# Will this change to a Trainium2 kernel pass its check?

The kernel runs 3 model parts in a row (pythia, gemma, granited) on the 8 cores of one Trainium2 chip. It is written with Tile and Bass and kept as a source tree under src/, which a build step joins into one file. The check builds it, runs it in the instruction-level simulator with the race detector on, and compares the outputs with a reference. The source before the change passes.

## The change

~~~diff
--- a/src/gemma/down.py
+++ b/src/gemma/down.py
@@ -2,15 +2,19 @@
 from src.common.exchange import open_block, row_halves
 from src.common.handover import store
 from src.common.matmul import accumulate
+from src.common.order import run
 from src.common.vector import add_scaled, times
 from src.gemma.config import COLS, D, NG, NT
 from src.gemma.consts import row_gain
 from src.gemma.oproj import my_share, scale, share
 from src.gemma.plan import allocate_down
 ORDER = [(r, g, j) for some in (range(6), (6, 7)) for g in range(NG) for r in some for j in range(3)]
-def product(k, t):
-    z = k.bank("down", [P, COLS])
-    accumulate(k.nc, z[:], [(k.hid[t, g][:, r, j, :], k.w_down[9 * r + 3 * g + j]) for r, g, j in ORDER])
+def product(k, t, beside):
+    z, half = k.bank("down", [P, COLS]), len(ORDER) // 2
+    pairs = [(k.hid[t, g][:, r, j, :], k.w_down[9 * r + 3 * g + j]) for r, g, j in ORDER]
+    accumulate(k.nc, z[:], pairs[:half], last=False)
+    run(beside, 1)
+    accumulate(k.nc, z[:], pairs[half:], first=False)
     my_share(k, t, "z", z[:])
     k.last_part = times(k.nc, k.zg[t % 2][:], z[:], k.g_m2[:])
 def finish(k, t):
@@ -24,18 +28,19 @@
     store(k, k.nc.sync, slice(P * t, P * t + P), slice(0, D), k.out_rows[t][:].rearrange("p r c -> p (r c)"))
 def next_rows(k):
     return k.out_rows[0][0:32].rearrange("p r c -> p (r c)")[:, 0:2048]
-def down(k):
+def down(k, beside):
     allocate_down(k)
     k.map.free("xs")
     k.g_m2 = row_gain(k, k.map.tile("xs", "g_m2", [P, COLS], F32), 1)
     k.ex_out = open_block(k, "gemma_out", [k.rows["z"], *k.out_rows], 2 * NT, 6)
     for t in range(NT):
-        product(k, t)
+        product(k, t, beside if t else iter(()))
         share(k, t, "z")
         if t:
             finish(k, t - 1)
         else:
             k.ex_hid.settle()
+        run(beside, 1)
         yield
 def finish_last(k):
     finish(k, NT - 1)
--- a/src/granited/attention.py
+++ b/src/granited/attention.py
@@ -89,8 +89,8 @@
     v, s, t = k.nc.vector, k.nc.scalar, k.nc.tensor
     qkv, r = projections(k, l, xt, gain, wkv, beside_norm)
     s_ps = scores(k)
+    vx = new_values(k, qkv, r)
     beside_scores()
-    vx = new_values(k, qkv, r)
     bias, sums, pn, tot, rinv, pr = (small(k, name, 1) for name in ("bias", "sums", "pn", "tot", "rinv", "pr"))
     row_shift(k.nc, bias[:], s_ps[:, :, 0:129])
     p = act(k, "p", [128, 2, 128])
--- a/src/granited/layers.py
+++ b/src/granited/layers.py
@@ -14,10 +14,15 @@
     build_patterns(k)
     zero_backgrounds(k)
 def prepare(k):
+    constants(k)
     k.gains = transpose_rows(k, k.gain_rows[:], "const", "gains")
-    key_blocks(k, 0, BLOCKS)
+    yield
     build_rotations(k)
     build_late(k)
+    yield
+    for block in BLOCKS:
+        key_blocks(k, 0, [block])
+        yield
 def take_input(k, x):
     own_columns(k, k.own[:], x, OWN)
     k.xt = transpose_rows(k, x, "xt", "xt_in")
--- a/src/schedule.py
+++ b/src/schedule.py
@@ -10,7 +10,7 @@
 from src.granited import plan as granited_plan
 from src.granited.config import LAYERS
 from src.granited.consts import load_small
-from src.granited.layers import behind_attention, constants, first_attention, layer, prepare, take_input
+from src.granited.layers import behind_attention, first_attention, layer, prepare, take_input
 from src.pythia import loads as pythia_loads
 from src.pythia import plan as pythia_plan
 from src.pythia.down import down as pythia_down
@@ -56,23 +56,23 @@
     k.loads, k.keys_relay = granited_loads.batches(k), Relay(k, "keys", ("pe", "dve", "act"))
     load_small(k)
     later_groups(g)
-    tiles = down(g)
+    steps = prepare(k)
+    tiles = down(g, steps)
     run(tiles, 1)
     k.loads.advance(g.last_part)
-    constants(k)
     run(tiles, 1)
     k.loads.advance(g.last_part)
     store_tile(g, 0)
     run(tiles, 1)
     k.loads.advance(g.last_part)
     store_tile(g, 1)
-    prepare(k)
     run(tiles)
+    run(steps)
     k.loads.advance(g.last_part)
     take_input(k, next_rows(g))
     mix = first_attention(k, lambda: finish_last(g))
+    behind_attention(k, 0, mix)
     g.ex_out.settle()
-    behind_attention(k, 0, mix)
     return k
 def schedule(program, ins, outs):
     p = pythia_stages(program, ins["pythia"], outs[0])
~~~

## Review

The change interleaves the prepare steps of src/granited/layers.py with the gemma down tiles. This read of src/granited/layers.py is to show what the split steps call. Which helpers do prepare, constants, first_attention and behind_attention use?

~~~text
$ cat -n src/granited/layers.py | sed -n '1,75p'
1	from src.common.base import ACTF
2	from src.common.exchange import open_block
3	from src.common.handover import own_columns
4	from src.granited.attention import attention
5	from src.granited.config import LAYERS, OWN
6	from src.granited.consts import (
7	    build_early, build_late, build_patterns, build_rotations, gain_tile, transpose_rows, zero_backgrounds,
8	)
9	from src.granited.keys import BLOCKS, join_kv, key_blocks
10	from src.granited.mlp import down, mlp
11	from src.granited.residual import add_and_gather, finish, open_output, project_out, transpose_own
12	def constants(k):
13	    build_early(k)
14	    build_patterns(k)
15	    zero_backgrounds(k)
16	def prepare(k):
17	    k.gains = transpose_rows(k, k.gain_rows[:], "const", "gains")
18	    key_blocks(k, 0, BLOCKS)
19	    build_rotations(k)
20	    build_late(k)
21	def take_input(k, x):
22	    own_columns(k, k.own[:], x, OWN)
23	    k.xt = transpose_rows(k, x, "xt", "xt_in")
24	    k.gain_a = gain_tile(k, "g_a", 0)
25	def first_attention(k, beside_scores):
26	    k.ex = open_block(k, "granited", list(k.recv.values()), 4 * LAYERS - 1, 2)
27	    k.nc.scalar.preload_act_table(ACTF.Sqrt)
28	    mg = attention(k, 0, k.xt, k.gain_a, None, lambda: join_kv(k, 0), beside_scores)
29	    k.xr = transpose_own(k)
30	    return mg
31	def layer(k, l):
32	    gain = gain_tile(k, "g_a", l)
33	    wkv = join_kv(k, l)
34	    behind_attention(k, l, attention(k, l, k.xt, gain, wkv))
35	def behind_attention(k, l, mg):
36	    gain = gain_tile(k, "g_m", l)
37	    ps = project_out(k, l, mg)
38	    k.xr = add_and_gather(k, ps, k.xr, k.recv["xm", l % 2])
39	    if l == LAYERS - 1:
40	        open_output(k)
41	    hg = mlp(k, l, k.recv["xm", l % 2], gain)
42	    if l + 1 < LAYERS:
43	        key_blocks(k, l + 1, BLOCKS[:2])
44	    ps = down(k, l, hg)
45	    if l + 1 < LAYERS:
46	        k.xt = k.recv["xa", l % 2]
47	        k.xr = add_and_gather(k, ps, k.xr, k.xt)
48	        key_blocks(k, l + 1, BLOCKS[2:])
49	    else:
50	        finish(k, ps, k.xr)
~~~

The schedule puts the granited loads between the down tiles by k.loads.advance. This read of src/granited/loads.py is to show which weights each advance fetches. Which batch brings the key cache?

~~~text
$ cat -n src/granited/loads.py | sed -n '1,80p'
1	from functools import partial
2	from src.common.stream import Batches, Load, whole
3	from src.granited.config import E, HID, KCH, LAYERS, OWN
4	from src.granited.plan import place
5	PLAN = (3, 2, 2, 2, 2, 1, 3, 2, 3, 1, 4, 1, 4, 1, 1, 1)
6	def tile(k, name, layer, shape):
7	    out = k.streamed[name, layer] = k.map.turn(place(name, layer), name, [128] + shape, n=1)
8	    return out
9	def of(k, layer, *names):
10	    return [k.streamed[name, layer] for name in names]
11	def rows(k, name, l):
12	    return k.ins[name][l].rearrange("(p c) n -> p c n", c=KCH)
13	def wq(k, l):
14	    return [whole(tile(k, "wq", l, [KCH, 256]), rows(k, "w_q", l))]
15	def wkv(k, l):
16	    return [whole(tile(k, name, l, [KCH, E]), rows(k, "w_" + name[1], l)) for name in ("wk", "wv")]
17	def kc(k, l):
18	    src = k.ins["k_past"][l].rearrange("b o (q s) e -> (b o q) s e", q=4)
19	    out = tile(k, "kc", l, [64 * E])
20	    return [Load([out], [(out[:].rearrange("p (s e) -> p s e", e=E), src)])]
21	def vc(k, l):
22	    src = k.ins["v_past"][l].rearrange("(b1 b2) o (p c) e -> (b2 o p) b1 (c e)", b2=2, c=4)
23	    return [whole(tile(k, "vc", l, [16, 4 * E]), src)]
24	def wo(k, l):
25	    return [whole(tile(k, "wo", l, [KCH, OWN]), k.ins["w_o"][l].rearrange("(c p) n -> p c n", p=128))]
26	def wgu(k, l, quarter):
27	    out, chunks = tile(k, f"wgu{quarter}", l, [2, 4, HID]), slice(4 * quarter, 4 * quarter + 4)
28	    return [Load([out], [(out[:, i], rows(k, name, l)[:, chunks, :]) for i, name in enumerate(("w_gate", "w_up"))])]
29	def wd(k, l, a):
30	    src = k.ins["w_down"][l].rearrange("(a p c) n -> a p c n", a=2, c=KCH)
31	    return [whole(tile(k, f"wd{a}", l, [KCH, OWN]), src[a])]
32	def batches(k):
33	    units = [partial(kc, k, 0)]
34	    for l in range(LAYERS):
35	        units += [partial(load, k, l) for load in (wq, wkv, vc, wo)]
36	        units += [partial(wgu, k, l, quarter) for quarter in range(4)]
37	        units += [partial(wd, k, l, a) for a in range(2)]
38	        units += [partial(kc, k, l + 1)] * (l + 1 < LAYERS)
39	    return Batches(k.stream, "granited", units, PLAN)
~~~

The schedule moves constants into the first prepare step. This read of src/granited/plan.py is to show the memory plan of the granited stage. In which regions do its tiles lie, and which names does it reserve?

~~~text
$ cat -n src/granited/plan.py | sed -n '1,80p'
1	from src.common.arena import Map
2	from src.common.base import F32
3	from src.common.layer import Layer
4	from src.granited.config import BATCH, D, KCH, KT_PITCH, LAYERS, OWN
5	def place(name, layer):
6	    n = layer % 2
7	    fixed = {"wk": "q0", "wv": "q0", "vc": "v1" if layer else "v0"}
8	    two = {"wq": "q%d", "kc": "k%d", "wo": "o%d", "wd0": "d%d0", "wd1": "d%d1"}
9	    two.update({"wgu0": "gu%d0", "wgu1": "gu%d0", "wgu2": "gu%d1", "wgu3": "gu%d1"})
10	    return fixed[name] if name in fixed else two[name] % n
11	def begin(program, ins, out):
12	    k = Layer(program, Map(program.arena, "granited"), ins, out)
13	    m, c, k.streamed = k.map, {}, {}
14	    k.gain_rows = m.tile("gain_rows", "gain_rows", [2 * LAYERS, D])
15	    for name, shape in (
16	        ("kt", [BATCH, KT_PITCH]), ("angles", [2, 32]), ("mask", [BATCH]), ("ones", [128]),
17	        ("rot_q0", [128]), ("rot_q1", [128]), ("rot_k", [128]),
18	        ("qx", [BATCH * 32 + 32]), ("ptx", [4, 16 * 32 + 32]), ("keep", [2, 64]),
19	        ("swap", [2, 2, 32]), ("full", [128]), ("rep_m", [4, BATCH]),
20	    ):
21	        c[name] = m.tile("const", name, [128] + shape)
22	    c["wide"], c["one"] = m.tile("const", "wide", [1, 2, 4, 32]), m.tile("const", "one", [1, 1])
23	    c["cs"] = m.tile("const", "cos_sin", [128, 2], F32)
24	    k.own = m.tile("const", "x_own", [BATCH, OWN])
25	    k.const = c
26	    k.recv = {}
27	    for name, region, shape in (
28	        ("mg", "recv", [8, 2 * BATCH]), ("xm", "xm", [KCH, BATCH]), ("hg", "recv", [2, KCH * BATCH]),
29	        ("xa", "recv2", [KCH, BATCH]),
30	    ):
31	        for l in range(2):
32	            k.recv[name, l] = m.tile(region, f"{name}_{l}", [128] + shape)
33	    return k
~~~

Batches follow PLAN, kc of layer 0 first; gain_rows is a tile of its own, and constants lie in region const. This read of src/granited/keys.py is to show what key_blocks does per block. Does splitting BLOCKS into single-block calls change banks, relay counts or order?

~~~text
$ cat -n src/granited/keys.py | sed -n '1,70p'
1	from src.common.base import BF16
2	from src.common.matmul import copy, transposes
3	from src.common.relay import bank_pipeline
4	from src.granited.config import E, KCH
5	from src.granited.loads import of
6	BLOCKS = ((0, 0), (0, 1), (1, 0), (1, 1))
7	ENGINES = ("dve", "act")
8	def key_blocks(k, layer, blocks):
9	    nc, kt, ident = k.nc, k.const["kt"], k.consts.ident
10	    (kc,) = of(k, layer, "kc")
11	    banks = [k.bank("kt", [128, 8, 128], BF16) for _ in range(min(2, len(blocks)))]
12	    def fill(ps, t, h):
13	        at = [128 * (2 * (8 * t + j) + h) for j in range(8)]
14	        return transposes(nc, [ps[:, j, :] for j in range(8)], [kc[:, a : a + 128] for a in at], ident[:])
15	    def empty(ps, t, h):
16	        dst = kt[:, :, 64 * h : 64 * h + 64].rearrange("p b (q u) -> p b q u", q=4)[:, :, :, 8 * t : 8 * t + 8]
17	        return copy(nc, ENGINES[h], dst, ps[:].rearrange("p u (b q) -> p b q u", q=4))
18	    steps = []
19	    for n, (t, h) in enumerate(blocks):
20	        last = all(other != h for _, other in blocks[n + 1 :])
21	        steps.append((
22	            lambda ps, t=t, h=h: fill(ps, t, h), ENGINES[h], lambda ps, t=t, h=h: empty(ps, t, h), [kt] * last,
23	        ))
24	    bank_pipeline(k.keys_relay, "key_blocks", steps, banks, [kc, ident])
25	def join_kv(k, layer):
26	    wk, wv = of(k, layer, "wk", "wv")
27	    t = k.map.turn("kv1" if layer else "kv0", "wkv", [128, KCH, 2 * E], n=1)
28	    k.nc.scalar.copy(t[:, :, 0:E], wk[:])
29	    k.nc.gpsimd.tensor_copy(t[:, :, E:], wv[:])
30	    return t
~~~

The plan does not show the addresses of the regions. This read of src/common/arena.py is to show how Map places, frees and turns tiles.

~~~text
$ cat -n src/common/arena.py | sed -n '1,80p'
1	from src.common.base import BF16, BYTES, F32
2	from src.common.plan import ALIGN, BANKS, REGIONS, check
3	BANK_BYTES = 2048
4	def tile_bytes(shape, dtype):
5	    size = BYTES[dtype]
6	    for n in shape[1:]:
7	        size *= n
8	    return (size + ALIGN - 1) // ALIGN * ALIGN
9	def by_slice(steps, tiles):
10	    return [(tile, i) for (a, b), tile in zip(steps, tiles) for i in range(b - a)]
11	class Arena:
12	    def __init__(self, sbuf, psum):
13	        check()
14	        self.sbuf, self.psum, self.made = sbuf, psum, 0
15	    def bank(self, n, shape, dtype=F32, name="ps"):
16	        self.made += 1
17	        return self.psum.tile(list(shape), dtype, name=f"{name}_{self.made}", offset=n * BANK_BYTES)
18	class Map:
19	    def __init__(self, arena, layer):
20	        self.arena, self.regions, self.banks = arena, REGIONS[layer], BANKS.get(layer, {})
21	        self.used, self.turns = dict.fromkeys(self.regions, 0), {}
22	        self.calls = dict.fromkeys(self.banks, 0)
23	    def _reserve(self, region, name, size):
24	        start, room = self.regions[region]
25	        at = self.used[region]
26	        assert at + size <= room, (region, name, at, size, room)
27	        self.used[region] = at + size
28	        return start + at
29	    def tile(self, region, name, shape, dtype=BF16):
30	        at = self._reserve(region, name, tile_bytes(shape, dtype))
31	        return self.arena.sbuf.tile(list(shape), dtype, name=name, offset=at)
32	    def tiles(self, region, name, n, shape, dtype=BF16):
33	        return [self.tile(region, f"{name}{i}", shape, dtype) for i in range(n)]
34	    def turn(self, region, name, shape, dtype=BF16, n=2):
35	        size = tile_bytes(shape, dtype)
36	        if (region, name) not in self.turns:
37	            self.turns[region, name] = [self._reserve(region, name, n * size), size, 0]
38	        at, room, count = ring = self.turns[region, name]
39	        assert size <= room, (region, name, size, room)
40	        ring[2] += 1
41	        return self.arena.sbuf.tile(list(shape), dtype, name=name, offset=at + count % n * room)
42	    def free(self, *regions):
43	        for region in regions:
44	            self.used[region] = 0
45	            for key in [k for k in self.turns if k[0] == region]:
46	                del self.turns[key]
47	    def bank(self, use, shape, dtype=F32):
48	        banks = self.banks[use]
49	        n = banks[self.calls[use] % len(banks)]
50	        self.calls[use] += 1
51	        return self.arena.bank(n, shape, dtype, use)
~~~

The lines so far leave to check: granited bank kt against gemma bank down; the gains and const bytes written earlier; the keys relay counts with one block per call; ex_out settled later. This read of src/common/plan.py asks where these banks and regions lie.

~~~text
$ cat -n src/common/plan.py | sed -n '1,80p'
1	SBUF_BYTES = 212480
2	ALIGN = 32
3	def stack(at, **sizes):
4	    out = {}
5	    for name, size in sizes.items():
6	        assert size % ALIGN == 0, (name, size)
7	        out[name] = (at, size)
8	        at += size
9	    assert at <= SBUF_BYTES, (out, at)
10	    return out
11	REGIONS = {
12	    "shared": stack(210688, shared=1792),
13	    "pythia": {
14	        **stack(0, wup=51200, hmT=20480, head=89600),
15	        **stack(161280, att=28960, hid=10240, mix=3072, early=4480, late=2656),
16	        **stack(0, sum=16384, y=20480),
17	        **stack(55296, part=16384, dn=66560, recv=20480, spare=2560, land=19456, res=9504),
18	    },
19	    "gemma": {
20	        **stack(36864, w_qkv=18432, xT=18432, wo=9216, wr=9216, w0=24576, qkv=18432, mixT=16384, q=8192),
21	        **stack(184320, low=5920, att=12384),
22	        **stack(0, hid3=18432, hid0=18432, hid2=18432, hid1=18432),
23	        **stack(116736, h2=18432, w1=24576, w2=24576),
24	        **stack(190240, x1T=4096, mlp=8288, tok=928, first=2176, xs=2304, x1=2656),
25	        **stack(135168, down1=8064),
26	        **stack(159744, out=18432),
27	        **stack(82944, mine=5632),
28	    },
29	    "granited": {
30	        **stack(0, gu01=16384, xm=2048, q0=12288, act=6144, gu00=16384, small=2048, o0=8192, q1=8192, gain=2048),
31	        **stack(73728, gu10=16384, gu11=16384, d00=8192, d01=8192, d10=8192, d11=8192, recv2=3968),
32	        **stack(143232, k0=8192, v1=8192),
33	        **stack(159744, k1=8192, o1=8192),
34	        **stack(178176, recv=6144, const=18304, kv1=4096),
35	        **stack(159744, rows=4096),
36	        **stack(63488, v0=8192),
37	        **stack(130656, kv0=4096),
38	        **stack(156192, xt=1024),
39	        **stack(184320, gain_rows=4096),
40	    },
41	}
42	LIVE = (
43	    "pythia: wup hmT head att hid mix early late",
44	    "pythia: wup hmT dn att hid mix early late",
45	    "pythia: sum y part dn recv spare land res hid mix late, gemma: w_qkv first",
46	    "pythia: sum y recv spare land res late, gemma: w_qkv first xT wo wr w0 qkv att xs",
47	    "pythia: y, gemma: w_qkv first xT wo wr w0 qkv mixT q low att xs",
48	    "gemma: wo wr w0 h2 mixT low x1T mlp tok first xs x1 w2",
49	    "gemma: hid3 hid0 hid2 hid1 wo wr w0 h2 w1 w2 low x1T mlp tok first xs x1, shared: shared",
50	    "gemma: hid1 hid2 hid3 wo w0 down1 out mine tok first xs x1, granited: q0 k0 const",
51	    "gemma: hid2 hid3 wo w0 down1 out mine tok first xs x1, granited: q0 k0 o0 v0 const",
52	    "gemma: hid3 wo w0 down1 out mine tok first xs x1, granited: q0 k0 o0 v0 gu00 xt act small gain kv0 const recv",
53	    "gemma: out mine tok first xs x1, granited: q0 k0 o0 v0 gu00 gu01 xm recv2 xt act small gain kv0 const recv",
54	    "granited: gu01 xm q0 act gu00 small o0 q1 gain gu10 gu11 d00 d01 d10 d11 recv2 k0 v1 k1 o1 kv1 const recv,"
55	    "shared: shared",
56	)
57	BANKS = {
58	    "pythia": {
59	        "warm": (3,), "ga": (6,), "rot": (2,), "norm": (4, 5, 6, 7), "norm3": (6, 7, 6), "qkv": (0, 1, 2, 3, 4, 5),
60	        "qkt": (0, 1, 5, 6), "scores": (2,), "probs": (3,), "values": (7,), "mix": (6,), "bup": (6,),
61	        "up": (4, 5, 0, 1), "down": (0, 1, 2, 3), "sums": (4, 5),
62	    },
63	    "gemma": {
64	        "xT": (0, 1, 6), "k": (2,), "v": (3,), "rot": (7,), "q": (4, 5), "scores": (6,), "probs": (1,), "mix": (7,),
65	        "gain": (7, 2), "warm": (4, 5, 5, 5), "row": (1,), "y": (2, 3), "mean_y": (0,), "mean_x": (6,), "x1T": (0, 7),
66	        "r2": (6,), "unit": (4, 5, 2, 3), "unit_relay": (2, 3, 4, 5, 0, 1), "down": (6, 7), "mean_z": (0,),
67	    },
68	    "granited": {"s": (6,), "kt": (5, 0), "mm": (1, 2, 3), "small": (4,)},
69	}
70	def check():
71	    for line in LIVE:
72	        used = []
73	        for part in line.split(","):
74	            layer, names = part.strip().split(":")
75	            used += [(*REGIONS[layer][name], f"{layer} {name}") for name in names.split()]
76	        used.sort()
77	        for (a, size, one), (b, _, other) in zip(used, used[1:]):
78	            assert a + size <= b, f"{one} overlaps {other}: {line}"
~~~

The lines of src/granited/keys.py hand the steps to bank_pipeline with the last kt tile listed per engine. This read of src/common/relay.py is to show the increments and waits. Does one block per call leave an engine without its count?

~~~text
$ cat -n src/common/relay.py | sed -n '1,80p'
1	from contextlib import contextmanager
2	class Relay:
3	    def __init__(self, k, name, engines):
4	        nc = k.nc
5	        self.tc = k.tc
6	        self.queues = {"pe": nc.tensor, "dve": nc.vector, "act": nc.scalar}
7	        self.sems = {e: k.tc.alloc_semaphore(f"{name}_{e}") for e in engines}
8	    @contextmanager
9	    def section(self, name):
10	        self.counts, self.done = dict.fromkeys(self.sems, 0), {}
11	        with self.tc.tile_critical(name=name, done=self.done):
12	            yield self
13	            for engine in self.sems:
14	                if self.counts[engine]:
15	                    self.finished((self.sems[engine], self.counts[engine]), [])
16	    def signal(self, engine, ins):
17	        ins.then_inc(self.sems[engine], 1)
18	        self.counts[engine] += 1
19	        return self.sems[engine], self.counts[engine]
20	    def wait(self, engine, mark):
21	        self.queues[engine].wait_ge(*mark)
22	    def finished(self, mark, tiles):
23	        self.done.setdefault(mark, []).extend(t[:] for t in tiles)
24	def bank_pipeline(relay, name, steps, banks, read, emptied_read=()):
25	    out = []
26	    with relay.section(name):
27	        for n, (fill, engine, empty, tiles) in enumerate(steps):
28	            ps = banks[n % len(banks)]
29	            if n >= len(banks):
30	                relay.wait("pe", out[n - len(banks)])
31	            full = relay.signal("pe", fill(ps))
32	            relay.wait(engine, full)
33	            out.append(relay.signal(engine, empty(ps)))
34	            relay.finished(out[-1], tiles)
35	        for n in range(max(0, len(steps) - len(banks)), len(steps)):
36	            relay.finished(out[n], [banks[n % len(banks)]])
37	        relay.finished(full, read)
38	        relay.finished(out[-1], emptied_read)
~~~

The plan puts gemma region mine at 82944 to 88576 inside granited gu10 at 73728 to 90112, and gemma out at 159744, where granited k1 starts. Settling ex_out after behind_attention may therefore open an overwrite hazard. The lines of src/gemma/down.py in the diff open gemma_out as ex_out. This read of src/common/exchange.py is to show the semaphores behind it. What does a settle of ex_out wait on?

~~~text
$ cat -n src/common/exchange.py | sed -n '1,80p'
1	import concourse.bass as bass
2	from src.common.base import GROUP, N_CORES
3	from src.common.routes import BY_XOR, TO_ROOT, arms, engines, route
4	RING = 59
5	class Exchange:
6	    def __init__(self, tc):
7	        self.tc, self.blocks = tc, []
8	def open_block(k, name, outs, arrivals, lanes, pile=False):
9	    blocks = k.exchange.blocks
10	    blocks.append(Block(k.exchange.tc, name, outs, arrivals, lanes, pile, first=not blocks))
11	    return blocks[-1]
12	class Block:
13	    def __init__(self, tc, name, outs, arrivals, lanes, pile, first):
14	        self.tc, self.pile = tc, pile
15	        n = RING if first else arrivals + lanes
16	        self.block = tc.collective(replica_groups=GROUP, shared_outs=[o[:] for o in outs], sems=n, stream=name)
17	        self.cc = self.block.__enter__()
18	        slots = list(self.cc.sems)[n - arrivals - lanes :]
19	        self.arrivals, self.lanes = slots[:arrivals], slots[arrivals:]
20	        self.unread = []
21	        self.expected = {}
22	    def arrival(self):
23	        sem = self.arrivals.pop(0)
24	        self.expected[id(sem)] = 0
25	        return sem
26	    def landed(self, sem, acquire):
27	        return self.cc.wait_inc(sem, self.expected.pop(id(sem)), acquire=[a[:] for a in acquire])
28	    def turn(self):
29	        self.lanes.append(self.lanes.pop(0))
30	    def _lane(self):
31	        lane = self.lanes[0]
32	        if not self.pile:
33	            self.turn()
34	            while any(u[0] is lane for u in self.unread):
35	                self.settle_oldest()
36	        return lane
37	    def settle_oldest(self):
38	        lane = self.unread[0][0]
39	        mine = [u for u in self.unread if u[0] is lane]
40	        self.unread = [u for u in self.unread if u[0] is not lane]
41	        count = sum(u[1] for u in mine)
42	        sources = [source for u in mine for source in u[2]]
43	        self.cc.wait_inc(lane, count, acquire_for_writing=sources, block_collective=True)
44	    def settle(self, keep=0):
45	        while len(self.unread) > keep:
46	            self.settle_oldest()
47	    def release(self, tile):
48	        while any(source.tensor.name == tile[:].tensor.name for u in self.unread for source in u[2]):
49	            self.settle_oldest()
50	    def _sent(self, lane, count, sources):
51	        if self.block is not None:
52	            self.block.__exit__(None, None, None)
53	            self.block = None
54	        self.unread.append((lane, count, sources))
55	    def broadcast(self, dst, src, to=None, **pattern):
56	        arrived, lane = to or self.arrivals.pop(0), self._lane()
57	        inc = self.cc.remote_dma_broadcast_einops(dst, src, remote_sem=arrived, local_sem=lane, **pattern)
58	        self._sent(lane, self.tc.nc.gpsimd.remote_dma_broadcast_local_sem_inc, [src])
59	        if to is None:
60	            self.cc.wait_inc(arrived, inc, acquire=[dst])
61	        else:
62	            self.expected[id(to)] += inc
63	    def everyone(self, dst, src, pattern):
64	        self.broadcast(dst, src, repeat=pattern)
65	    def direct(self, sends, landing, packets=None):
66	        arrived, lane = self.arrivals.pop(0), self._lane()
67	        due, sent = [], set()
68	        for rank, chip in arms(self.tc):
69	            due = due or arriving(sends, chip)
70	            mine = [(route(chip[rank], chip[to], mask), chip[to], dst, src) for to, mask, dst, src in sends(rank, chip)]
71	            self.cc.remote_dma_fused([transfer(*one, arrived, packets) for one in mine], local_sem=lane)
72	            sent.add(sum(engines(mask) for mask, *_ in mine))
73	            if len(set(due)) > 1 and due[rank]:
74	                self.cc.wait_inc(arrived, due[rank], acquire=[landing[:]])
75	        (count,) = sent
76	        self._sent(lane, count, [src for *_, src in mine])
77	        if len(set(due)) == 1:
78	            self.cc.wait_inc(arrived, due[0], acquire=[landing[:]])
79	    def to_mate(self, dst, src, landing):
80	        self.direct(lambda rank, chip: [(rank ^ 1, None, dst(rank), src(rank))], landing)
~~~

The exchange lines show that settle waits on the lane semaphores with acquire_for_writing on the sources. This read of the end of src/gemma/plan.py is to show allocate_down. Where do out_rows, rows z and zg lie?

~~~text
$ cat -n src/gemma/plan.py | sed -n '80,110p'
80	def allocate_down(k):
81	    m = k.map
82	    k.out_rows = m.tiles("out", "out_rows", NT, [P, N_CORES, COLS])
83	    k.out_mine = m.tiles("mine", "out_mine", NT, [P, COLS])
84	    k.zg = m.tiles("mine", "zg", 2, [P, COLS], F32)
85	    k.row["z"], k.rows["z"] = m.tile("mine", "row_z", [P, P], F32), m.tile("mine", "rows_z", [P, P], F32)
~~~

Where the granited loads advance stays open. This grep is limited to src/granited. Which granited lines advance the loads, settle a block or take banks and tiles?

~~~text
$ grep -rnE 'advance\(|settle|release\(|\.bank\(|\.turn\(' src/granited
src/granited/norm.py:6:    return k.map.turn("small", f"{name}{cols}", [128, cols], dtype)
src/granited/norm.py:8:    g = k.bank("small", [128, BATCH])
src/granited/norm.py:15:    xg = k.map.turn("act", "xg", [128, KCH, BATCH], n=1)
src/granited/norm.py:33:    ms = k.bank("small", [128, parts[0].shape[1]])
src/granited/mlp.py:9:    ps = k.bank("mm", [128, 2, 128])
src/granited/mlp.py:34:    ht = k.bank("mm", [128, 128], BF16)
src/granited/mlp.py:36:    k.loads.advance(gate)
src/granited/mlp.py:37:    send = k.map.turn("act", "h_send", [128, 128])
src/granited/mlp.py:45:    ps = k.bank("mm", [128, 2, BATCH])
src/granited/mlp.py:52:        k.loads.advance(last)
src/granited/consts.py:34:    turn = k.bank("small", [128, 2])
src/granited/consts.py:51:    ps = k.bank("mm", [128, KCH, n], BF16)
src/granited/consts.py:57:    t = k.map.turn("gain", "gain_" + name, [128, KCH, BATCH], n=1)
src/granited/attention.py:10:    return k.map.turn("act", name, shape, dtype, n=1)
src/granited/attention.py:12:    ps = k.bank("mm", [128, 3, BATCH])
src/granited/attention.py:21:    ps = k.bank("mm", [128, GRP, BATCH])
src/granited/attention.py:22:    ps_k = k.bank("small", [128, BATCH])
src/granited/attention.py:28:    qx, kt, ps = k.const["qx"], k.const["kt"], k.bank("s", [128, 2, 512])
src/granited/attention.py:50:        k.loads.advance(k.last_rotated)
src/granited/attention.py:61:    vx = k.bank("small", [128, E], BF16)
src/granited/attention.py:68:        pt = k.bank("mm", [128, 2, 128], BF16)
src/granited/attention.py:77:    ptx, mix = k.const["ptx"], k.bank("mm", [128, E])
src/granited/attention.py:109:    mt = k.bank("mm", [64, 128], BF16)
src/granited/attention.py:111:    send = k.map.turn("act", "mix_send", [64, 2, 2 * BATCH])
src/granited/attention.py:114:    k.loads.advance(gate)
src/granited/loads.py:7:    out = k.streamed[name, layer] = k.map.turn(place(name, layer), name, [128] + shape, n=1)
src/granited/residual.py:9:    ps = k.bank("mm", [128, 2, BATCH], BF16)
src/granited/residual.py:12:    xr = k.map.turn("recv2", "xr", [128, 2, BATCH], F32)
src/granited/residual.py:16:    ps, (wo,) = k.bank("mm", [128, 2, BATCH]), of(k, l, "wo")
src/granited/residual.py:20:    k.loads.advance(last)
src/granited/residual.py:23:    send = k.map.turn("act", "x_send", [128, 2 * BATCH])
src/granited/residual.py:29:    new = k.map.turn("recv2", "xr", [128, 2, BATCH], F32)
src/granited/residual.py:39:    rows = k.bank("mm", [BATCH, 2, 128], BF16)
src/granited/keys.py:11:    banks = [k.bank("kt", [128, 8, 128], BF16) for _ in range(min(2, len(blocks)))]
src/granited/keys.py:27:    t = k.map.turn("kv1" if layer else "kv0", "wkv", [128, KCH, 2 * E], n=1)
~~~

The row of advances shows batches five and six in attention, seven in src/granited/residual.py, eight and nine in mlp. Batch nine has wgu1 of layer 1 in region gu10 over mine, which holds out_mine and row_z. Line 52 of src/granited/mlp.py advances batch nine inside behind_attention, so wgu1 of layer 1 is allocated over out_mine before the new settle. This grep in docs asks the rule for a tile placed by offset over an older one that is accessed afterwards.

~~~text
$ grep -rnE '(offset=|same bytes|overlap|older tile|earlier tile|old tile).*(releas|last|wait|cycle|deadlock|access)|(releas|cycle|deadlock).*(tile|slot|offset)' docs
(library or docs, not printed)
~~~

The grep pointed to docs/trainium-docs/programming-models/02-tile.md, line 48 on tiles placed by offset and line 246 on a release that depends on all accessors. This read of lines 44 to 58 asks what a write does when an older overlapping tile has accesses later in the trace.

~~~text
$ cat -n docs/trainium-docs/programming-models/02-tile.md | sed -n '44,58p'
(library or docs, not printed)
~~~

By line 48, the first write of a tile placed by offset is held back until tiles written before it on the same bytes are no longer used. What stays open is the settle traced behind batch nine. Does the changed kernel pass the check?

## Verdict

1. The change spreads constants, gains, rotations and key blocks over the down tiles, takes new_values ahead of finish_last, and settles ex_out after behind_attention.
2. Order: the first step follows ex_hid.settle in src/gemma/down.py; key blocks start at the end of tile 1, after the batch with kc. gain_rows shares offset 184320 with kt, but the gains step precedes the key blocks.
3. Banks: down has 6 and 7; kt has 5 and 0, mm 1 to 3, small 4. The split product therefore shares no bank with the steps between its halves. Bank 0 (mean_z) and bank 1 (row) are tiles, whose reuse Tile makes wait. Four kt calls instead of two keep the parity. vx keeps bank 4.
4. Relay: each one-block section lists its exact pe and dve or act count.
5. Heaviest risk: batch nine (mlp.py 52) loads wgu1 of layer 1, likely at 81920 to 90112, over out_mine and row_z in mine (82944 to 88576), before the settle in program order. Tile holds back the first write of a tile placed by offset until tiles written before it on the same bytes are no longer used, likely counting that settle as a use, which needs nothing from the load: no cycle seen.
6. Open: whether a later-traced wait counts as last use. Likely harmless.

Forecast: passes.

## The check

~~~text
tile_stack_pythia_gemma_granited.py: 50 modules, 2477 lines
Relative error of output 0 in the simulator: 3.905e-03
Relative error of output 1 in the simulator: 6.765e-03
Relative error of output 2 in the simulator: 7.908e-03
1 passed
~~~

## What the pass rests on

The check passed, so the settle behind behind_attention did no harm; the output does not say why. Does a later line of src/schedule.py settle ex_out again at the end, should the line g.ex_out.settle be taken away?

~~~text
$ cat -n src/schedule.py | sed -n '50,95p'
50	def gemma_stages(k):
51	    last = attention(k)
52	    output_projections(k, last)
53	    first_group(k)
54	def gemma_to_granited(program, g, ins, out):
55	    k = granited_plan.begin(program, ins, out)
56	    k.loads, k.keys_relay = granited_loads.batches(k), Relay(k, "keys", ("pe", "dve", "act"))
57	    load_small(k)
58	    later_groups(g)
59	    steps = prepare(k)
60	    tiles = down(g, steps)
61	    run(tiles, 1)
62	    k.loads.advance(g.last_part)
63	    run(tiles, 1)
64	    k.loads.advance(g.last_part)
65	    store_tile(g, 0)
66	    run(tiles, 1)
67	    k.loads.advance(g.last_part)
68	    store_tile(g, 1)
69	    run(tiles)
70	    run(steps)
71	    k.loads.advance(g.last_part)
72	    take_input(k, next_rows(g))
73	    mix = first_attention(k, lambda: finish_last(g))
74	    behind_attention(k, 0, mix)
75	    g.ex_out.settle()
76	    return k
77	def schedule(program, ins, outs):
78	    p = pythia_stages(program, ins["pythia"], outs[0])
79	    g = pythia_to_gemma(program, p, ins["gemma"], outs[1])
80	    gemma_stages(g)
81	    r = gemma_to_granited(program, g, ins["granited"], outs[2])
82	    for n in range(1, LAYERS):
83	        layer(r, n)
84	    for block in (r.ex, r.ex_rows):
85	        block.settle()
~~~

The kernel of this check holds the split product. This read of src/gemma/down.py is to show the changed lines as they now stand, with the calls of run and the settle of ex_hid.

~~~text
$ cat -n src/gemma/down.py | sed -n '10,55p'
10	from src.gemma.plan import allocate_down
11	ORDER = [(r, g, j) for some in (range(6), (6, 7)) for g in range(NG) for r in some for j in range(3)]
12	def product(k, t, beside):
13	    z, half = k.bank("down", [P, COLS]), len(ORDER) // 2
14	    pairs = [(k.hid[t, g][:, r, j, :], k.w_down[9 * r + 3 * g + j]) for r, g, j in ORDER]
15	    accumulate(k.nc, z[:], pairs[:half], last=False)
16	    run(beside, 1)
17	    accumulate(k.nc, z[:], pairs[half:], first=False)
18	    my_share(k, t, "z", z[:])
19	    k.last_part = times(k.nc, k.zg[t % 2][:], z[:], k.g_m2[:])
20	def finish(k, t):
21	    add_scaled(k.nc, k.out_mine[t][:], k.zg[t % 2][:], scale(k, t, "z"), k.x1[:, t, :])
22	    rows = k.out_rows[t]
23	    if t:
24	        k.ex_out.root(rows, k.out_mine[t][:], lambda rank: rows[:, rank, :])
25	    else:
26	        k.ex_out.all_gather(row_halves(lambda rank, part: rows[part, rank, :], k.out_mine[t]), rows, 32)
27	def store_tile(k, t):
28	    store(k, k.nc.sync, slice(P * t, P * t + P), slice(0, D), k.out_rows[t][:].rearrange("p r c -> p (r c)"))
29	def next_rows(k):
30	    return k.out_rows[0][0:32].rearrange("p r c -> p (r c)")[:, 0:2048]
31	def down(k, beside):
32	    allocate_down(k)
33	    k.map.free("xs")
34	    k.g_m2 = row_gain(k, k.map.tile("xs", "g_m2", [P, COLS], F32), 1)
35	    k.ex_out = open_block(k, "gemma_out", [k.rows["z"], *k.out_rows], 2 * NT, 6)
36	    for t in range(NT):
37	        product(k, t, beside if t else iter(()))
38	        share(k, t, "z")
39	        if t:
40	            finish(k, t - 1)
41	        else:
42	            k.ex_hid.settle()
43	        run(beside, 1)
44	        yield
45	def finish_last(k):
46	    finish(k, NT - 1)
47	    for t in range(2, NT):
48	        store_tile(k, t)
~~~

The loop at line 84 settles r.ex and r.ex_rows but not ex_out, so line 75 is the last settle of ex_out in the schedule. Which lines of lib/concourse/tile.py say when Pool resets the descriptor rings?

~~~text
$ grep -rnE 'REBASE|rebase|descriptor ring|resets the rings' lib/concourse/tile.py
(library or docs, not printed)
~~~

Lines 656 to 665 of lib/concourse/tile.py, named by the grep, tell when resets happen and what Bacc refuses. This read of lines 640 to 718 is to show them with their surroundings. Does leaving out the last settle of ex_out meet a build refusal, or does it merely leave bytes unguarded?

~~~text
$ cat -n lib/concourse/tile.py | sed -n '640,718p'
(library or docs, not printed)
~~~

By these lines Bacc refuses a schedule in which a REBASE comes before a slot's wait, the REBASE of the next run excepted, so a missing last wait likely builds. This patch takes away line 75 of src/schedule.py. Does the load of wgu1 then race with the sends from out_mine?

The settle in src/schedule.py line 75 makes Pool wait on the lanes of gemma_out and gives the sources out_mine and row_z back. The load of wgu1 for layer 1, advanced in src/granited/mlp.py line 52, likely lies at 81920 to 90112, over region mine at 82944 to 88576. Tile delays its first write until the last use of the older tiles, likely counting this settle though it is traced later. Without it, no wait on their own lanes covers the root sends from out_mine, so the race detector should likely report a RaceCondition.

~~~diff
--- a/src/schedule.py
+++ b/src/schedule.py
@@ -72,7 +72,6 @@
     take_input(k, next_rows(g))
     mix = first_attention(k, lambda: finish_last(g))
     behind_attention(k, 0, mix)
-    g.ex_out.settle()
     return k
 def schedule(program, ins, outs):
     p = pythia_stages(program, ins["pythia"], outs[0])
~~~

The build likely goes through, and the simulator should stop with a RaceCondition between the load of wgu1 of layer 1 and a remote DMA that reads out_mine.

~~~text
tile_stack_pythia_gemma_granited.py: 50 modules, 2476 lines
E   concourse.bass_interp.WorkerRaceCondition: Worker process crashed during simulation: 1 (exit code 1), 2 (exit code 1), 3 (exit code 1), 5 (exit code 1), 6 (exit code 1), 7 (exit code 1), 8 (exit code 1)
E   Worker 1 raised bass_rust.SemaphoreRace: Pool (I-21890) clears semaphore 145:collective_20_88 from 40 to 0 but is not ordered after these increments of it, which may then land after it:
E     Pool (I-10331) (incremented it to 40)
E   (The other workers' errors are in this exception's `raised`, and on stderr.)
1 failed
~~~

## Why

In src/schedule.py, g.ex_out.settle() now follows behind_attention. In src/common/exchange.py it reaches a wait_inc with block_collective=True for each lane still unsettled. The changed kernel passed. With that line alone removed, worker 1 raised SemaphoreRace: Pool's clear of collective_20_88 from 40 to 0 was not ordered after Pool's increment to 40. So the settle, even at its later place, supplied the order this clear lacked; the semaphore is likely a gemma_out lane. The runs do not isolate the split product, the one-block key sections or new_values, nor show whether the settle protects out_mine.

The verdict was right; the forecast for the removal slipped in expecting a RaceCondition on out_mine, whereas the one printed error, worker 1's, concerned a semaphore's clear.

The kernel passed with the ex_out settle before behind_attention and with it after, and the changed kernel failed on an unordered semaphore clear without it.

Read before the verdict: src/granited/layers.py:1-75, src/granited/loads.py:1-80, src/granited/plan.py:1-80, src/granited/keys.py:1-70, src/common/arena.py:1-80, src/common/plan.py:1-80, src/common/relay.py:1-80, src/common/exchange.py:1-80, src/gemma/plan.py:80-110, docs/trainium-docs/programming-models/02-tile.md:44-58.
